# Will this change to a Trainium2 kernel pass its check?

The kernel runs 3 model parts in a row (qformer, siglip, santa) on the 8 cores of one Trainium2 chip. It is written with Tile and Bass and kept as a source tree under src/, which a build step joins into one file. The check builds it, runs it in the instruction-level simulator with the race detector on, and compares the outputs with a reference. The source before the change passes.

## The change

~~~diff
--- a/src/common/consts.py
+++ b/src/common/consts.py
@@ -17,10 +17,11 @@
                 "fold32": ([128, 32], F32),
                 "zeros": ([128, 512], BF16),
                 "spill": ([128, 1], F32),
+                "blank": ([1, 1], F32),
             },
         )
         self.eye, self.eye4, self.ones, self.ones4, self.fold, self.power, *rest = at.values()
-        self.eye32, self.fold32, self.zeros, self.spill = rest
+        self.eye32, self.fold32, self.zeros, self.spill, self.blank = rest
         self.read_only = (self.eye, self.eye4, self.ones, self.ones4, self.fold, self.power, self.zeros)
         self.close = (self.ones, self.eye, self.power)
         self.quarter = (self.ones4, self.eye4)
--- a/src/common/order.py
+++ b/src/common/order.py
@@ -53,6 +53,16 @@
         for line, n in marks:
             more = [whole(t) for t in tensors if id(t) not in self.fixed]
             self.done.setdefault((self.lines[line], n), []).extend(more)
+    def tail(self, *engines):
+        kit, consts = self.kit, self.kit.consts
+        for engine in engines:
+            spot = consts.spill if engine == "act" else consts.blank
+            if engine == "act":
+                mark = self.op("act", (), kit.act.activation, spot[0:1, :], consts.zeros[0:1, 0:1], kit.ACT.Copy)
+                self.keep([mark], consts.zeros)
+            else:
+                mark = self.op(engine, (), self.engines[engine].memset, spot[0:1, :], 0.0)
+            self.keep([mark], spot)
     def rest(self, *tensors):
         self.keep([*self.count.items()], *tensors)
     def banks(self, marks, *numbers):
--- a/src/qformer/layer.py
+++ b/src/qformer/layer.py
@@ -30,14 +30,14 @@
         s.keep([marks[2]], plan.q_a, plan.q_b, plan.k_a, plan.k_b)
         s.keep([marks[2]], plan.v, plan.p, plan.pT)
         s.rest(plan.cols_self, *plan.soft.tensors, consts.eye, consts.ones)
+        s.tail("act", "dve")
     wires.push("mix1", lambda rank: [(half_mates(rank), plan.all1[:, rank // 2, :], plan.mix1[:, :])], 4)
 KEYS = range(0, 3), range(3, 11)
 KEYS_BANK = 2
 def source_rows(kit, plan, stream):
     with section(kit, "source_rows") as s:
-        touched = touch(s, 3, plan.w_o[:, 5, 0:384])
         started = close.residual(s, FIRST, plan.b_o, plan.x)
-        pace(s, 4, 5)
+        touch(s, 3, plan.w_o[:, 5, 0:384])
         tiles = (0, 2, "act"), (1, 3, "dve"), (2, 4, "act"), (3, 0, "dve")
         out = [source.turn(s, plan, *tiles[0])]
         gate = s.gate(("pe", s.count["pe"]))
@@ -76,6 +76,7 @@
         s.keep([paired, *projected], plan.all1)
         s.rest(plan.thirds, plan.xn, plan.w_o, plan.w_ck, plan.w_cv, plan.w_2, plan.memT)
         s.rest(plan.cols_a, *plan.stats.tensors, kit.consts.eye, kit.consts.power)
+        s.tail("act", "dve")
     for name in ("keys a", "keys b"):
         wires.swap(name, source.swap(plan, name))
 SCORES = (4, 0, 6)
@@ -123,6 +124,7 @@
         s.banks([mixed[1]], VALUES[1])
         s.keep([marks[2]], plan.cv, *plan.cpT)
         s.rest(plan.cols_a)
+        s.tail("act", "dve")
     wires.push("mix2", lambda rank: [(half_mates(rank), plan.all2[:, rank // 2, :], plan.mix2[:, :])], 4)
 def feed_forward(kit, plan, wires, stream, pack):
     consts, rows, sums, banks, spots = kit.consts, (0, 1), (4, 7), (5, 6), (0, 1)
@@ -163,6 +165,7 @@
         s.rest(pack.cols, plan.cols_c, *plan.stats.tensors, consts.eye, consts.power, consts.eye4, consts.ones, consts.ones4)
         s.keep([summed[1]], plan.hid_rows, plan.b_up)
         s.banks(normed[2:3], 2)
+        s.tail("act", "dve")
     wires.post("parts", [scatter(plan.parts[:, :], plan.part[:, :], "R (S r) n -> S (R r) n")])
 def hand_over(kit, plan, wires, stream, next_plan):
     consts = kit.consts
@@ -193,6 +196,7 @@
         s.banks([done], 0, 5, 6)
         s.rest(plan.rows, plan.wide, plan.y0, plan.g_m, plan.b_m, *plan.stats.tensors[:4])
         s.rest(consts.fold, consts.eye, consts.power)
+        s.tail("dve")
     wires.post("xn0", [gather(plan.all_xn0T[:, :, :], plan.xn0T[:, :], ROWS)])
     with section(kit, "behind_xn0") as s:
         gate = s.gate(delay=LEAVE)
--- a/src/santa/layer.py
+++ b/src/santa/layer.py
@@ -27,6 +27,7 @@
         s.keep([far], plan.own, plan.far)
         s.rest(received, plan.hT, plan.w, plan.b, pack.cols)
         s.rest(kit.consts.ones)
+        s.tail("dve")
     wires.post("qkv", [scatter(plan.received[:, :, :], plan.sent[:, :], "R (S b) n -> S b R n")])
 def attend(kit, plan, wires, stream):
     stream.batch("w_o of santa", kit.lines.opened + 1)
@@ -48,6 +49,7 @@
         s.banks(last[1:], 2)
         s.rest(plan.received, plan.q, plan.k, plan.k_row, plan.kT, plan.v, plan.p, plan.pT)
         s.rest(*plan.soft.tensors, kit.consts.eye)
+        s.tail("dve")
     wires.post("mix", [gather(plan.all_mix[:, :, :], plan.mix[:, :], ROWS)])
 def finish(kit, plan, wires, x):
     with section(kit, "santa_close") as s:
--- a/src/siglip/attention.py
+++ b/src/siglip/attention.py
@@ -65,10 +65,8 @@
     first = chain(s, wide, pairs(1, slice(c.HEAD, c.HEAD + 128)), turned[2:4], start=False)
     mixed = first, chain(s, thin, pairs(1, slice(c.HEAD + 128, 3 * c.HEAD)))
     return turned, exps, mixed
-def send_copies(s, plan, mixed):
-    kit = s.kit
-    copies = lambda tensor: tensor[:, :, :].rearrange("p (c i) n -> p c (i n)", i=2)
-    mix = lambda bank, n: kit.f32(bank)[:n, 0:256].unsqueeze(1).to_broadcast([n, 4, 256])
-    a = add_col(s, "dve", copies(plan.mix_a), mix(2, 128), plan.b_mix[0][:, :], mixed[:1])
-    return a, add_col(s, "act", copies(plan.mix_b), mix(3, c.THIN), plan.b_mix[1][:, :], mixed[1:])
+def finish(s, plan, mixed):
+    flat = lambda tensor: tensor[:, :, :].rearrange("p t n -> p (t n)")
+    a = add_col(s, "dve", flat(plan.mix_a), s.kit.f32(2)[:, 0:256], plan.b_mix[0][:, :], mixed[:1])
+    return a, add_col(s, "act", flat(plan.mix_b), s.kit.f32(3)[: c.THIN, 0:256], plan.b_mix[1][:, :], mixed[1:])
 
--- a/src/siglip/layer.py
+++ b/src/siglip/layer.py
@@ -1,5 +1,6 @@
 from src.common.exchange import gather, scatter
 from src.common.matmul import pace, preload, touch
+from src.common.mesh import half_mates
 from src.common.order import LEAVE, section
 from src.santa import config as after
 from src.santa import project
@@ -15,7 +16,7 @@
         touch(s, 0, plan.w_in[:, 0, 0, :])
         q_out, k_out, v_done, scored, gathered = attention.project(s, plan, received)
         turned, exps, mixed = attention.attend(s, plan, scored, v_done)
-        evacuated = attention.send_copies(s, plan, mixed)
+        evacuated = attention.finish(s, plan, mixed)
         s.keep(evacuated[:1], plan.mix_a)
         s.keep(evacuated[1:], plan.mix_b)
         for n, bank in ((0, 1), (2, 5), (3, 6)):
@@ -28,8 +29,13 @@
         s.rest(plan.xT, plan.w_in, plan.w_qkv, plan.pack.cols, plan.q, plan.k, plan.v, plan.p, plan.pT)
         s.rest(plan.b_heads, *plan.b_mix, *plan.soft.tensors)
         s.rest(kit.consts.eye)
-    thin = scatter(plan.all_b[:, :], plan.mix_b[:, :, :], "R i S n -> S (R i) n")
-    wires.post("mix3", [scatter(plan.all_a[:, :, :], plan.mix_a[:, :, :], "R p S n -> S p R n"), thin])
+        s.tail("act", "dve")
+    def sends(rank):
+        thin = plan.all_b[rank * c.THIN : (rank + 1) * c.THIN, :]
+        for t in range(2):
+            yield half_mates(t), plan.all_a[:, rank, :], plan.mix_a[:, t, :]
+            yield half_mates(t), thin, plan.mix_b[:, t, :]
+    wires.push("mix3", sends, 8)
 def feed_forward(kit, plan, wires, stream, all_y0):
     rows, sums, banks, spots = (5, 6, 7), (3, 4, 2), (0, 6, 1), (7, 5, 0)
     stream.batch("v of santa", kit.lines.opened + 1)
@@ -66,6 +72,7 @@
         s.rest(plan.x1, plan.xn, plan.hmT, plan.hid, plan.hid_rows, plan.b_up, plan.all_a, plan.all_b, plan.w_o, plan.w_thin, plan.w_up)
         s.rest(plan.w_down_a, plan.w_down_b, all_y0, plan.x, plan.b_o, plan.b_down, plan.pack.cols, *plan.stats.tensors)
         s.rest(kit.consts.eye, kit.consts.power, kit.consts.eye4, kit.consts.ones, kit.consts.ones4, kit.consts.zeros)
+        s.tail("act", "dve")
     wires.post("parts3", [scatter(plan.parts[:, :], plan.part[:, :], "R (S r) n -> S (R r) n")])
 def hand_over(kit, plan, wires, stream, next_plan):
     with section(kit, "siglip_fold") as s:
@@ -85,6 +92,7 @@
         s.banks([done], 5)
         s.rest(plan.y1, plan.wide, next_plan.w_kv, *plan.stats.tensors[:4])
         s.rest(kit.consts.fold, kit.consts.eye, kit.consts.power)
+        s.tail("act", "dve")
     wires.post("xn3", [gather(plan.all_xn3T[:, :, :], plan.xn3T[:, :], "R p n -> S p R n")])
     with section(kit, "siglip_widen") as s:
         s.keep([fold.widen(s, plan)], plan.y1_wide, plan.y1)
--- a/src/siglip/plan.py
+++ b/src/siglip/plan.py
@@ -26,7 +26,7 @@
             **lay("act", {"hid_rows": bf(128, c.HIDDEN)}),
             **lay("kv", {"s_xn": bf(128, c.DIM), "hmT": bf(128, c.TILES, c.HALF), "s_hid": bf(128, c.HIDDEN_TILES, c.HALF)}),
             **lay("row", {"x": bf(128, c.ONCE), "x1": bf(128, c.DIM), "wide": bf(16, c.DIM)}),
-            **lay("wire", {"s_mix_a": bf(128, 8, c.HALF), "s_mix_b": bf(c.THIN, 8, c.HALF), "s_all_a": bf(128, 8, c.HALF),
+            **lay("wire", {"s_mix_a": bf(128, 2, c.HALF), "s_mix_b": bf(c.THIN, 2, c.HALF), "s_all_a": bf(128, 8, c.HALF),
                            "s_all_b": bf(128, c.HALF), "s_part": bf(128, c.DIM), "s_parts": bf(128, c.DIM)}, at=22080),
             **lay("wire", {"xn3T": bf(128, 16 * c.TILES), "all_xn3T": bf(128, 8, 16 * c.TILES), "x2_cols": bf(128, 256),
                            "y1_wide": bf(16, 2048), "y1": bf(32, c.DIM)}),
~~~

## Review

The diff adds a tail method to src/common/order.py, called at the end of many sections, and moves calls in source_rows. This look asks how the section object records operations, counts, gates and kept tensors, since tail relies on op, keep and engines there.

~~~text
$ cat -n src/common/order.py | sed -n '1,80p'
1	from contextlib import contextmanager
2	ENGINES = ("pe", "act", "dve", "pool")
3	RING = 8
4	LEAVE = 2400
5	VECTORS = 3
6	class Lines:
7	    def __init__(self, tc):
8	        names = [*ENGINES, *(f"load{k}" for k in range(RING)), *(f"vec{k}" for k in range(VECTORS))]
9	        self.semaphores = {name: tc.alloc_semaphore(name) for name in names}
10	        self.gate, self.opened = tc.alloc_semaphore("gate"), 0
11	def whole(tensor):
12	    return tensor[tuple(slice(None) for _ in tensor.shape)]
13	class Section:
14	    def __init__(self, kit, lines, done):
15	        self.kit, self.lines, self.done = kit, lines, done
16	        self.count, self.reached, self.first, self.fixed = {}, {}, None, {}
17	        self.engines = {"pe": kit.pe, "act": kit.act, "dve": kit.dve, "pool": kit.pool, "sp": kit.sp}
18	    def mark(self, line, ins, by=1):
19	        ins.then_inc(self.lines[line], by)
20	        self.count[line] = self.count.get(line, 0) + by
21	        self.first = self.first or (line, self.count[line])
22	        return line, self.count[line]
23	    def wait(self, engine, *marks):
24	        for mark in marks:
25	            line, n = mark
26	            if self.reached.get((engine, line), 0) < n:
27	                self.engines[engine].wait_ge(self.lines[line], n)
28	                self.reached[engine, line] = n
29	    def op(self, engine, after, call, *args, **kwargs):
30	        self.wait(engine, *after)
31	        return self.mark(engine, call(*args, **kwargs))
32	    def early(self, engine, *tensors, cols=None):
33	        for tensor in tensors:
34	            spot = tensor[(slice(0, 1),) * len(tensor.shape)]
35	            if engine == "act":
36	                zeros, more = self.kit.consts.zeros, {} if cols is None else {"bias": cols[0:1, :]}
37	                func = self.kit.ACT.Copy if cols is None else self.kit.ACT.Identity
38	                mark = self.op("act", (), self.kit.act.activation, spot, zeros[0:1, 0:1], func, **more)
39	                self.keep([mark], zeros)
40	            else:
41	                mark = self.op(engine, (), self.engines[engine].memset, spot, 0.0)
42	        self.wait(engine, mark)
43	    def gate(self, *marks, delay=0):
44	        self.wait("pool", *marks)
45	        lines = self.kit.lines
46	        self.kit.pool.nop(**({"cycle_cnt": delay} if delay else {})).then_inc(lines.gate, 1)
47	        lines.opened += 1
48	        return lines.opened
49	    def keep(self, marks, *tensors):
50	        for t in tensors:
51	            if id(t) in self.kit.fixed:
52	                self.fixed[id(t)] = t
53	        for line, n in marks:
54	            more = [whole(t) for t in tensors if id(t) not in self.fixed]
55	            self.done.setdefault((self.lines[line], n), []).extend(more)
56	    def rest(self, *tensors):
57	        self.keep([*self.count.items()], *tensors)
58	    def banks(self, marks, *numbers):
59	        self.keep(marks, *(self.kit.arena.banks[k] for k in numbers))
60	@contextmanager
61	def section(kit, name):
62	    done = {}
63	    with kit.tc.tile_critical(name=name, done=done):
64	        s = Section(kit, kit.lines.semaphores, done)
65	        yield s
66	        s.rest()
67	        if s.fixed:
68	            line, n = s.first
69	            done.setdefault((s.lines[line], n), []).extend(whole(t) for t in s.fixed.values())
~~~

The section object restarts its counts at zero, and keep (lines 49-55) files tensors under a semaphore count unless they are in kit.fixed. This look asks where spill, fixed, tile_critical and early appear and who else writes spill.

~~~text
$ grep -rnE 'spill|fixed|tile_critical|\.early\(|read_only|def touch|def pace|def preload|cycle_cnt' src
src/schedule.py:85:    kit.fixed = {id(t) for t in kit.consts.read_only}
src/common/kit.py:17:        self.fixed = set()
src/common/order.py:16:        self.count, self.reached, self.first, self.fixed = {}, {}, None, {}
src/common/order.py:46:        self.kit.pool.nop(**({"cycle_cnt": delay} if delay else {})).then_inc(lines.gate, 1)
src/common/order.py:51:            if id(t) in self.kit.fixed:
src/common/order.py:52:                self.fixed[id(t)] = t
src/common/order.py:54:            more = [whole(t) for t in tensors if id(t) not in self.fixed]
src/common/order.py:63:    with kit.tc.tile_critical(name=name, done=done):
src/common/order.py:67:        if s.fixed:
src/common/order.py:69:            done.setdefault((s.lines[line], n), []).extend(whole(t) for t in s.fixed.values())
src/common/consts.py:19:                "spill": ([128, 1], F32),
src/common/consts.py:23:        self.eye32, self.fold32, self.zeros, self.spill = rest
src/common/consts.py:24:        self.read_only = (self.eye, self.eye4, self.ones, self.ones4, self.fold, self.power, self.zeros)
src/common/matmul.py:34:def preload(s, func, after=()):
src/common/matmul.py:36:    mark = s.op("act", after, s.kit.act.activation, consts.spill[:, :], consts.zeros[:, 0:1], func)
src/common/matmul.py:37:    s.keep([mark], consts.spill)
src/common/matmul.py:38:    if s.kit.fixed:
src/common/matmul.py:48:def touch(s, bank, weights):
src/common/matmul.py:52:def pace(s, rounds, bank):
src/common/matmul.py:56:    kit.pe.nop(cycle_cnt=1)
src/common/matmul.py:60:            kit.pe.nop(cycle_cnt=PAUSE)
src/qformer/layer.py:86:        s.early("dve", plan.cq_a, plan.cq_b, plan.soft.nb, plan.soft.rc)
src/qformer/layer.py:175:        s.early("dve", plan.stats.tensors[0], plan.rows, plan.y0, plan.wide, plan.xn0T)
src/santa/layer.py:13:        s.early("act", plan.hT[:, 1, :], cols=pack.col("b_a of santa"))
src/santa/layer.py:14:        s.early("dve", plan.hT)
src/santa/layer.py:15:        s.early("dve", plan.sent)
src/santa/layer.py:35:        s.early("act", plan.k_row)
src/santa/layer.py:36:        s.early("dve", plan.q)
src/santa/layer.py:54:        s.early("dve", plan.y2)
src/siglip/layer.py:10:        s.early("act", plan.xT[:, 5, :], cols=plan.b_mix[0][:, :])
src/siglip/layer.py:11:        s.early("dve", plan.xT)
src/siglip/layer.py:73:        s.early("act", plan.y1)
src/siglip/layer.py:74:        s.early("dve", plan.stats.tensors[0], plan.wide, plan.xn3T)
~~~

The same lines left open how those counts meet the semaphores' values. From tile_critical with its done argument at line 63, this look asks where the library defines it and how done is used.

~~~text
$ grep -rnE 'tile_critical|done:|done=' lib/concourse
(library or docs, not printed)
~~~

The grep answered where sections are declared: lib/concourse/tile_rust.pyi line 849, done at 854. The src grep put spill in matmul.py line 36 as its other writer. This look asks what done demands of tiles, semaphore counts and the last increment of each engine.

~~~text
$ cat -n lib/concourse/tile_rust.pyi | sed -n '845,924p'
(library or docs, not printed)
~~~

The src grep showed twelve early calls. The diff replaces post by push for mix3 and drops a pace call; this look asks where push, post, half_mates, batch and their semaphores are set and used in src/common.

~~~text
$ grep -rnE 'push\(|\.post\(|half_mates|\.swap\(|def |wait_ge|sem_clear|alloc_semaphore' src/common
src/common/norm.py:7:    def __init__(self, kit, name, zone, at, rows, chunks):
src/common/norm.py:12:    def size(chunks):
src/common/norm.py:14:    def view(self, chunks, rows):
src/common/norm.py:18:    def __init__(self, st, mv, ve, rs, nm):
src/common/norm.py:20:def statistics(s, stats, chunks, eps, after):
src/common/norm.py:25:def finish_statistics(s, stats, eps, seen):
src/common/norm.py:31:def shift(s, stats, root):
src/common/norm.py:33:def normalize(s, engine, stats, out, in_, after):
src/common/norm.py:39:def turn_once(s, stats, root, normed, part, bank, out, columns=lambda t: slice(t * 128, (t + 1) * 128)):
src/common/kit.py:8:    def __init__(self, tc, ins, outs, slab):
src/common/kit.py:19:    def read_half(self, engine):
src/common/mesh.py:4:def half_mates(rank):
src/common/arena.py:19:    def __init__(self, nc, slab):
src/common/arena.py:31:    def total():
src/common/arena.py:33:    def place(self, name, zone, at, shape, dtype=BF16):
src/common/arena.py:40:    def line_up(self, zone, items, at=0):
src/common/arena.py:49:    def f32(self, bank):
src/common/arena.py:52:    def bf16(self, bank):
src/common/arena.py:54:    def wide(self, bank):
src/common/stream.py:3:    def __init__(self, kit, loads):
src/common/stream.py:5:    def batch(self, until, gate=None, flight=RING):
src/common/stream.py:9:                kit.sp.wait_ge(kit.lines.gate, gate)
src/common/stream.py:29:def unique(tensors):
src/common/stream.py:31:def small(s, line, queue, loads):
src/common/stream.py:35:def by_rows(name, tensor, src):
src/common/stream.py:37:def by_threes(name, tensor, src, pieces=slice(None)):
src/common/stream.py:41:def by_blocks(name, tensor, src):
src/common/stream.py:43:def row(tensor, src, at=0):
src/common/order.py:7:    def __init__(self, tc):
src/common/order.py:9:        self.semaphores = {name: tc.alloc_semaphore(name) for name in names}
src/common/order.py:10:        self.gate, self.opened = tc.alloc_semaphore("gate"), 0
src/common/order.py:11:def whole(tensor):
src/common/order.py:14:    def __init__(self, kit, lines, done):
src/common/order.py:18:    def mark(self, line, ins, by=1):
src/common/order.py:23:    def wait(self, engine, *marks):
src/common/order.py:27:                self.engines[engine].wait_ge(self.lines[line], n)
src/common/order.py:29:    def op(self, engine, after, call, *args, **kwargs):
src/common/order.py:32:    def early(self, engine, *tensors, cols=None):
src/common/order.py:43:    def gate(self, *marks, delay=0):
src/common/order.py:49:    def keep(self, marks, *tensors):
(89 lines in all)
~~~

The src grep showed half_mates in src/common/mesh.py line 4 and no push inside the first 40 lines; the library stub did not explain done. The diff moves mix3 to push, so this look asks who defines and calls push, post and half_mates.

~~~text
$ grep -rnE 'def (push|post|swap|half_mates)|\.(push|post)\(|half_mates|class Wires|import.*(Wires|exchange)' src
src/common/mesh.py:4:def half_mates(rank):
src/common/exchange.py:14:    def post(self, name, sends):
src/common/exchange.py:20:    def push(self, name, sends, senders):
src/common/exchange.py:34:    def swap(self, name, sends):
src/qformer/layer.py:3:from src.common.mesh import half_mates
src/qformer/layer.py:33:    wires.push("mix1", lambda rank: [(half_mates(rank), plan.all1[:, rank // 2, :], plan.mix1[:, :])], 4)
src/qformer/layer.py:126:    wires.push("mix2", lambda rank: [(half_mates(rank), plan.all2[:, rank // 2, :], plan.mix2[:, :])], 4)
src/qformer/layer.py:166:    wires.post("parts", [scatter(plan.parts[:, :], plan.part[:, :], "R (S r) n -> S (R r) n")])
src/qformer/layer.py:196:    wires.post("xn0", [gather(plan.all_xn0T[:, :, :], plan.xn0T[:, :], ROWS)])
src/qformer/layer.py:201:    wires.post("y0", [gather(plan.all_y0[:, :, :], plan.y0[:, :], "R (t r) n -> S (R r) t n", t=2)])
src/qformer/source.py:38:def swap(plan, name):
src/qformer/plan.py:84:    def posts(self):
src/santa/layer.py:30:    wires.post("qkv", [scatter(plan.received[:, :, :], plan.sent[:, :], "R (S b) n -> S b R n")])
src/santa/layer.py:51:    wires.post("mix", [gather(plan.all_mix[:, :, :], plan.mix[:, :], ROWS)])
src/santa/plan.py:34:    def posts(self, before):
src/siglip/layer.py:32:    wires.post("mix3", [scatter(plan.all_a[:, :, :], plan.mix_a[:, :, :], "R p S n -> S p R n"), thin])
src/siglip/layer.py:69:    wires.post("parts3", [scatter(plan.parts[:, :], plan.part[:, :], "R (S r) n -> S (R r) n")])
src/siglip/layer.py:88:    wires.post("xn3", [gather(plan.all_xn3T[:, :, :], plan.xn3T[:, :], "R p n -> S p R n")])
src/siglip/layer.py:91:    wires.post("cols3", [scatter(plan.x2_cols[:, :], plan.y1_wide[:, :], "R r (S n) -> S (R r) n")])
src/siglip/plan.py:48:    def posts(self, before):
~~~

The src grep placed touch, pace and preload in src/common/matmul.py lines 34-60. The diff reorders touch after close.residual and drops pace in source_rows; this look asks which waits, banks and marks these helpers carry.

~~~text
$ cat -n src/common/matmul.py | sed -n '1,70p'
1	from concourse import mybir
2	ALU = mybir.AluOpType
3	ACT = mybir.ActivationFunctionType
4	def chain(s, out, pairs, after=(), start=True, stop=True, each=None):
5	    s.wait("pe", *after)
6	    last = len(pairs) - 1
7	    for i, (lhs_t, rhs) in enumerate(pairs):
8	        if each:
9	            s.wait("pe", each[i])
10	        ins = s.kit.pe.matmul(out, lhs_t, rhs, start=start and i == 0, stop=stop and i == last)
11	    return s.mark("pe", ins)
12	def flips(s, moves, after=(), base=0):
13	    s.wait("pe", *after)
14	    for out, in_ in moves:
15	        rows = slice(base, base + in_.shape[0])
16	        ins = s.kit.pe.transpose(out, in_, s.kit.consts.eye[rows, rows])
17	    return s.mark("pe", ins)
18	def columns(s, bank, pieces, out, after=()):
19	    kit = s.kit
20	    s.wait("pe", *after)
21	    for col, first, row in pieces:
22	        spot = kit.f32(bank)[first : first + row.shape[1], col : col + 1]
23	        ins = kit.pe.matmul(spot, row, kit.consts.ones[:, 0:1], start=True, stop=True)
24	    made = s.mark("pe", ins)
25	    parts, n = out.shape
26	    return lambda engine: copy(s, engine, out[:, :], kit.f32(bank)[:parts, :n], [made])
27	def add_col(s, engine, out, in_, col, after=(), scale=None):
28	    if engine == "act":
29	        return s.op("act", after, s.kit.act.activation, out, in_, ACT.Identity, bias=col)
30	    call = s.engines[engine].tensor_scalar
31	    if scale is None:
32	        return s.op(engine, after, call, out, in_, col, None, ALU.add)
33	    return s.op(engine, after, call, out, in_, col, scale, ALU.add, ALU.mult)
34	def preload(s, func, after=()):
35	    consts = s.kit.consts
36	    mark = s.op("act", after, s.kit.act.activation, consts.spill[:, :], consts.zeros[:, 0:1], func)
37	    s.keep([mark], consts.spill)
38	    if s.kit.fixed:
39	        s.keep([mark], consts.zeros)
40	    return mark
41	def warm(s, n, bank):
42	    zeros = s.kit.consts.zeros
43	    for _ in range(n):
44	        ins = s.kit.pe.matmul(s.kit.f32(bank), zeros[:, :128], zeros[:, :], start=True, stop=True)
45	    mark = s.mark("pe", ins)
46	    s.keep([mark], zeros)
47	    return mark
48	def touch(s, bank, weights):
49	    zeros, n = s.kit.consts.zeros, weights.shape[1]
50	    return chain(s, s.kit.f32(bank)[:, :n], [(zeros[:, :128], weights)])
51	PAUSE = 300
52	def pace(s, rounds, bank):
53	    kit, zeros = s.kit, s.kit.consts.zeros
54	    if s.count.get("pe"):
55	        s.wait("pe", ("pe", s.count["pe"]))
56	    kit.pe.nop(cycle_cnt=1)
57	    for k in range(rounds):
58	        ins = kit.pe.matmul(kit.f32(bank), zeros[:, :128], zeros[:, :], start=True, stop=True)
59	        if k < rounds - 1:
60	            kit.pe.nop(cycle_cnt=PAUSE)
61	    paced = s.mark("pe", ins)
62	    s.banks([paced], bank)
63	    s.keep([paced], zeros)
64	    return paced
65	def affine_col(s, engine, out, in_, gain, bias, after=()):
66	    if engine == "act":
67	        return s.op("act", after, s.kit.act.activation, out, in_, ACT.Identity, bias=bias, scale=gain)
68	    return s.op(engine, after, s.engines[engine].tensor_scalar, out, in_, gain, bias, ALU.mult, ALU.add)
69	def copy(s, engine, out, in_, after=(), scale=None):
70	    if scale is not None and engine != "act":
~~~

Post and push are in src/common/exchange.py lines 14 and 20; touch (lines 48-50) gives no bank release and passes chain no marks to wait for. From the new wires.push("mix3", sends, 8), this look asks what push does with the senders number, the list of sends and the semaphore.

~~~text
$ cat -n src/common/exchange.py | sed -n '1,60p'
1	from concourse import bass, mybir
2	from concourse.libnrt import PhysicalAddress, get_dma_mask_from_physical, logical_to_physical_core_id
3	from src.common.mesh import CORES
4	GROUP = [list(range(CORES))]
5	NODE = 128
6	DIE, ALL_ENGINES = 4, 0xFFFF
7	class Exchange:
8	    def __init__(self, kit, posts):
9	        self.kit, self.posts = kit, posts
10	        shared = [ap for aps in posts.values() for ap in aps]
11	        self.context = kit.tc.collective(replica_groups=GROUP, shared_outs=shared, sems=len(posts))
12	        self.cc = self.context.__enter__()
13	        self.slots = dict(zip(posts, self.cc.sems, strict=True))
14	    def post(self, name, sends):
15	        total = 0
16	        for kind, dst, src, pattern, sizes in sends:
17	            form = {kind: pattern, "sizes": sizes}
18	            total += self.cc.remote_dma_broadcast_einops(dst, src, remote_sem=self.slots[name], **form)
19	        self.cc.wait_inc(self.slots[name], total, acquire=list(self.posts[name]))
20	    def push(self, name, sends, senders):
21	        slot = self.slots[name]
22	        for arm in self.kit.tc.SwitchCoreId([mybir.EngineType.Pool], n=NODE):
23	            rank, transfers = arm.logical % CORES, []
24	            far = self.route(arm.logical, arm.logical ^ DIE)["dma_engine_mask"]
25	            for mask, other in ((ALL_ENGINES & ~far, 0), (far, DIE)):
26	                pieces = []
27	                for ranks, dst, src in sends(rank):
28	                    there = [self.route(arm.logical, arm.logical - rank + r) for r in ranks if (r ^ rank) & DIE == other]
29	                    to = [bass.Dst(dst, rid=way["routing_id"], pnc=way["pid"], write_sem=slot.sem) for way in there]
30	                    pieces += [([src], [one]) for one in to]
31	                transfers.append(bass.RemoteDMATransfer(dma_engine_mask=mask, pieces=pieces))
32	            self.cc.remote_dma_fused(transfers)
33	        self.cc.wait_inc(slot, senders * bin(far).count("1"), acquire=list(self.posts[name]))
34	    def swap(self, name, sends):
35	        for arm in self.kit.tc.SwitchCoreId([mybir.EngineType.Pool], n=NODE):
36	            route = self.route(arm.logical, arm.logical ^ 1)
37	            for dst, src in sends:
38	                self.cc.remote_dma(dst, src, remote_sem=self.slots[name], **route)
39	            total = len(sends) * engines(route)
40	        self.cc.wait_inc(self.slots[name], total, acquire=list(self.posts[name]))
41	    def to_first(self, name, sends):
42	        slot = self.slots[name]
43	        for arm in self.kit.tc.SwitchCoreId([mybir.EngineType.Pool], n=NODE):
44	            rank = arm.logical % CORES
45	            for dst, src in sends(rank):
46	                self.cc.remote_dma(dst, src, remote_sem=slot, **self.route(arm.logical, arm.logical - rank))
47	            if rank == 0:
48	                total = sum(len(sends(r)) * engines(self.route(r, 0)) for r in range(CORES))
49	                self.cc.wait_inc(slot, total, acquire=list(self.posts[name]))
50	    def store_on_first(self, dst, src):
51	        for arm in self.kit.tc.SwitchCoreId([mybir.EngineType.SP], n=NODE):
52	            if arm.logical % CORES == 0:
53	                self.kit.sp.dma_start(dst, src)
54	    @staticmethod
55	    def route(here, there):
56	        source, target = logical_to_physical_core_id(here), logical_to_physical_core_id(there)
57	        address = PhysicalAddress.from_phys(target)
58	        mask = get_dma_mask_from_physical(source, target)
59	        return {"pid": address.pnc, "routing_id": address.rid, "dma_engine_mask": mask}
60	    def close(self):
~~~

Lines 20-33 answered it: push waits for senders times the bits of the far mask, 8 times here, while sends yields two pieces per receiver, each a bass.Dst naming slot.sem. This look asks where remote_dma_fused and RemoteDMATransfer define the increments per destination.

~~~text
$ grep -rnE 'def remote_dma_fused|class RemoteDMATransfer|class Dst\b|write_sem.*(once|incre|each|last|per )|remote_dma_fused.*(sem|incr|piece)|pieces.*(sem|incr)' lib/concourse
(library or docs, not printed)
~~~

The grep pointed to remote_dma_fused in lib/concourse/tile.py lines 1141 and 1156 and to RemoteDMATransfer in lib/concourse/bass_core_rust.pyi line 451; the first says each write_sem in incremented gains one per engine. This look asks whether two pieces to one core give one increment or two.

~~~text
$ cat -n lib/concourse/bass_core_rust.pyi | sed -n '412,491p'
(library or docs, not printed)
~~~

Those stub lines did not show whether two pieces to one core merge; incremented at line 459 is only declared. The plan.py hunk moves s_all_a down after at=22080, and consts gains blank; this look asks which tensors share zone wire, its bounds, and what the posts list.

~~~text
$ grep -rnE '"wire"|"consts?"|zone|"s_all_b"|def posts|before|"mix3"|"received"|all_y0\b.*bf|HALF = |THIN = |DIM = ' src
src/common/norm.py:7:    def __init__(self, kit, name, zone, at, rows, chunks):
src/common/norm.py:10:        self.tensors = list(kit.line_up(zone, {f"{name}_{k}": f32(n) for k, n in sizes}, at).values())
src/common/arena.py:4:    "const": 4480,
src/common/arena.py:14:    "wire": 33088,
src/common/arena.py:33:    def place(self, name, zone, at, shape, dtype=BF16):
src/common/arena.py:34:        start, size = self.at[zone]
src/common/arena.py:38:        assert at % 32 == 0 and at + need <= size, (name, zone, at, need, size)
src/common/arena.py:40:    def line_up(self, zone, items, at=0):
src/common/arena.py:43:            placed[name] = self.place(name, zone, at, shape, dtype)
src/common/consts.py:8:            "const",
src/common/softmax.py:7:    def __init__(self, kit, name, zone, at, rows, n):
src/common/softmax.py:8:        placed = kit.line_up(zone, {f"{name}_{k}": ([rows, n], F32) for k in ("nb", "sm", "rc")}, at)
src/qformer/config.py:1:DIM = 768
src/qformer/config.py:3:HALF = 128
src/qformer/config.py:10:SOURCE_DIM = 1408
src/qformer/plan.py:68:            "wire",
src/qformer/plan.py:79:                "all_y0": bf(128, 2, c.DIM),
src/qformer/plan.py:84:    def posts(self):
src/santa/config.py:1:DIM = 2048
src/santa/config.py:10:THIN = 16
src/santa/plan.py:17:                "wire",
src/santa/plan.py:20:                    "received": bf(c.BLOCK, 8, c.COLS + 2 * c.THIN),
src/santa/plan.py:34:    def posts(self, before):
src/santa/plan.py:36:            "xn3": [before.all_xn3T[:, :, :]],
src/santa/plan.py:37:            "cols3": [before.x2_cols[:, :]],
src/santa/plan.py:38:            "y1": [before.all_y1[:, :, :, :]],
src/siglip/config.py:1:DIM = 1152
src/siglip/config.py:4:HALF = 128
src/siglip/config.py:9:THIN = COLS - 128
src/siglip/layer.py:32:    wires.post("mix3", [scatter(plan.all_a[:, :, :], plan.mix_a[:, :, :], "R p S n -> S p R n"), thin])
src/siglip/plan.py:29:            **lay("wire", {"s_mix_a": bf(128, 8, c.HALF), "s_mix_b": bf(c.THIN, 8, c.HALF), "s_all_a": bf(128, 8, c.HALF),
src/siglip/plan.py:30:                           "s_all_b": bf(128, c.HALF), "s_part": bf(128, c.DIM), "s_parts": bf(128, c.DIM)}, at=22080),
src/siglip/plan.py:31:            **lay("wire", {"xn3T": bf(128, 16 * c.TILES), "all_xn3T": bf(128, 8, 16 * c.TILES), "x2_cols": bf(128, 256),
src/siglip/plan.py:48:    def posts(self, before):
src/siglip/plan.py:50:            "y0": [before.all_y0[:, :, :]],
src/siglip/plan.py:51:            "mix3": [self.all_a[:, :, :], self.all_b[:, :]],
~~~

The zones are const 4480 and wire 33088 with an assert at arena.py line 38; posts holds all_a and all_b. The earlier wire tensors near qformer/plan.py line 68 and most const shapes were not shown, so this look asks whether blank fits and whether peers still use bytes 23104-25408 of wire.

~~~text
$ grep -rnE '": \(\[|^ {16}"[a-z0-9_]+": (bf|f32)\(|^(COLS|TILES|DIM_TILES|THIRD|ROWS|HEAD|KEYS|SOURCE_TILES|ONCE) = |"wire",|ceil|\+= need|align|-at % 32|[^_]at = |xn0T' src
src/schedule.py:50:        siglip.attend(kit, two, wires, one.all_xn0T)
src/schedule.py:65:    at = [load[0] for load in loads].index(name) + 1
src/common/arena.py:20:        self.nc, self.base, self.at = nc, slab, {}
src/common/consts.py:7:        at = kit.line_up(
src/common/consts.py:14:                "fold": ([128, 32], BF16),
src/common/consts.py:15:                "power": ([128, 1], F32),
src/common/consts.py:16:                "eye32": ([128, 128], F32),
src/common/consts.py:17:                "fold32": ([128, 32], F32),
src/common/consts.py:18:                "zeros": ([128, 512], BF16),
src/common/consts.py:19:                "spill": ([128, 1], F32),
src/common/softmax.py:8:        placed = kit.line_up(zone, {f"{name}_{k}": ([rows, n], F32) for k in ("nb", "sm", "rc")}, at)
src/qformer/cross.py:15:        at = slice(h * 64, (h + 1) * 64)
src/qformer/config.py:2:TILES = DIM // 128
src/qformer/config.py:5:HEAD = 64
src/qformer/config.py:7:COLS = HEAD * HEADS
src/qformer/config.py:11:SOURCE_TILES = SOURCE_DIM // 128
src/qformer/layer.py:8:ROWS = "R p n -> S p R n"
src/qformer/layer.py:34:KEYS = range(0, 3), range(3, 11)
src/qformer/layer.py:53:THIRD = range(0, 7), range(7, 11)
src/qformer/layer.py:175:        s.early("dve", plan.stats.tensors[0], plan.rows, plan.y0, plan.wide, plan.xn0T)
src/qformer/layer.py:192:        s.keep([done], plan.xn0T)
src/qformer/layer.py:196:    wires.post("xn0", [gather(plan.all_xn0T[:, :, :], plan.xn0T[:, :], ROWS)])
src/qformer/source.py:33:    out, at = s.kit.f32(bank)[:, m % 2 * 128 : m % 2 * 128 + 128], slice(m * 128, (m + 1) * 128)
src/qformer/close.py:23:            at = slice(q * 64, (q + 1) * 64)
src/qformer/plan.py:12:                "xs": bf(128, 2, c.DIM),
src/qformer/plan.py:13:                "x": bf(128, c.DIM),
src/qformer/plan.py:15:                "w_q": bf(128, c.TILES, c.COLS),
src/qformer/plan.py:16:                "w_k": bf(128, c.TILES, c.COLS),
src/qformer/plan.py:17:                "w_v": bf(128, c.TILES, c.COLS),
src/qformer/plan.py:19:                "q_a": bf(128, c.HALF),
src/qformer/plan.py:20:                "q_b": bf(64, c.HALF),
src/qformer/plan.py:21:                "k_a": bf(128, c.POSITIONS),
src/qformer/plan.py:22:                "k_b": bf(64, c.POSITIONS),
src/qformer/plan.py:23:                "v": bf(128, 2, c.COLS),
src/qformer/plan.py:24:                "p": bf(128, c.HEADS, c.POSITIONS),
src/qformer/plan.py:38:                "w_ck": bf(128, c.SOURCE_TILES, c.COLS),
src/qformer/plan.py:39:                "w_cv": bf(128, c.SOURCE_TILES, c.COLS),
src/qformer/plan.py:40:                "w_o": bf(128, c.TILES, c.DIM),
src/qformer/plan.py:41:                "w_co": bf(128, c.TILES, c.DIM),
src/qformer/plan.py:51:                "w_cq": bf(128, c.TILES, c.COLS),
(80 lines in all)
~~~

The last grep did not show the const shapes above fold or the offsets of the qformer wire tensors; it showed fold to spill in consts.py lines 14-19 and that siglip attention reads all_xn0T. Those offsets, the const total and the increments per piece stay open. This submission asks how the check ends.

## Verdict

1. The change adds closing operations by tail, turns mix3 from post into push with narrower mix tensors, moves touch and drops a pace in source_rows.
2. Tail: mark (order.py 18-22) raises the count, keep lists spill or blank at that count, and the closing rest at line 66 covers it. Zeros, if fixed, goes under the first mark. No printed line waits for a stale count.
3. source_rows: touch (matmul.py 48-50) now writes bank 3 after the residual. If FIRST held bank 3 that would damage it; the tiles tuple likely gives bank 3 to a later turn, so likely harmless. FIRST was not read: open.
4. Wire zone: all_a moves to 22080+512+512=23104, inside 33088. A slower peer may still read all_xn0T. Its offset was not read; it likely ends below 22080. Open.
5. Const zone: blank must fit within 4480 (arena.py 38). The full list was not read: open, likely fits.
6. The weightiest risk is the arrival count. The old post took its total from the library. Push (exchange.py 33) announces 8 times the far mask's engines, while sends yields two pieces per receiver. tile.py 1156 says each write_sem of incremented gains one per engine of a transfer, so both pieces to a core likely count once, giving 8 senders. Merging was not shown: open, but likely right.
7. On balance the kernel likely passes.

Forecast: passes.

## The check

~~~text
tile_stack_qformer_siglip_santa.py: 41 modules, 2029 lines
Relative error of output 0 in the simulator: 4.840e-03
Relative error of output 1 in the simulator: 6.041e-03
Relative error of output 2 in the simulator: 6.837e-03
1 passed
~~~

## What the pass rests on

The check passed with errors up to 6.837e-03, and it does not say why. The increments per piece remained open after lib/concourse/tile.py lines 1141 and 1156 came up. This look asks how remote_dma_fused counts arrivals of two pieces with the same destination semaphore.

~~~text
$ cat -n lib/concourse/tile.py | sed -n '1141,1200p'
(library or docs, not printed)
~~~

Those lines give one increment per engine for each write_sem of incremented, but do not say in words whether two pieces to one core merge; the passed run fits merging. This attempt asks whether a wait for two arrivals per sender, written as 16, can be met.

The safety of the push rests most on the senders value 8 at src/siglip/layer.py: exchange.py line 33 multiplies it by the engine bits of the far mask. The aim is a count that matches the arrivals, so that reads of all_a and all_b start after all eight senders and still start at all. Both pieces for one receiver lie in one transfer and likely raise its semaphore once per engine. If that holds, a target counted per piece, 16, asks for twice what ever arrives, and the run should stop with cores waiting on the mix3 semaphore.

~~~diff
--- a/src/siglip/layer.py
+++ b/src/siglip/layer.py
@@ -35,7 +35,7 @@
         for t in range(2):
             yield half_mates(t), plan.all_a[:, rank, :], plan.mix_a[:, t, :]
             yield half_mates(t), thin, plan.mix_b[:, t, :]
-    wires.push("mix3", sends, 8)
+    wires.push("mix3", sends, 16)
 def feed_forward(kit, plan, wires, stream, all_y0):
     rows, sums, banks, spots = (5, 6, 7), (3, 4, 2), (0, 6, 1), (7, 5, 0)
     stream.batch("v of santa", kit.lines.opened + 1)
~~~

The build likely succeeds and the run then ends in a deadlock whose text names a semaphore being waited for, since half of the awaited mix3 increments never come.

~~~text
tile_stack_qformer_siglip_santa.py: 41 modules, 2029 lines
E   concourse.bass_interp.DeadlockException: Deadlock detected!
Core 4 deadlocked waiting for Sem103 (dve), sem=134 is_ge 139 in I-2395
Core 4 deadlocked waiting for Sem103 (dve), sem=134 is_ge 135 in I-2396
Core 4 deadlocked waiting for Sem116 (gate), sem=6 is_ge 7 in I-2692
Core 4 deadlocked waiting for Sem101 (pe), sem=164 is_ge 166 in I-2385
Core 4 deadlocked waiting for Sem117 (collective_0_88), sem=80 is_ge 144 in I-10317
(cores stuck: [0, 1, 2, 3, 4, 5, 6, 7]; every core's waits and its program are in check.log)
1 failed
~~~

## Why

In `src/siglip/layer.py`, `sends` gives each receiver two pieces from every sender, one for `all_a` and one for `all_b`, and `push` puts both into one transfer. Line 33 of `src/common/exchange.py` announces `senders` times the set bits of the far mask. With 8 the check passed; with only that number raised to 16 the run deadlocked, core 4 waiting on `Sem117 (collective_0_88)` at 80 for 144. This fits two pieces of one transfer counting once per engine. No printed line names Sem117 as mix3, and no smaller count was tried. The runs do not isolate the `tail` calls, the moved `touch`, the dropped `pace` or the new place of `all_a`. To carry away: the pushes that held had `senders` equal to the cores sending to each receiver, 4 for mix1 and mix2 and, once pushed, 8 for mix3; counting mix3 per piece, 16, deadlocked.

Read before the verdict: src/common/order.py:1-80, lib/concourse/tile_rust.pyi:845-924, src/common/matmul.py:1-70, src/common/exchange.py:1-60, lib/concourse/bass_core_rust.pyi:412-491.
